# Will this change to a Trainium2 kernel pass its check?

The kernel runs 4 model parts in a row (moonenc, mixerb, ret350, qwenmoe) on the 8 cores of one Trainium2 chip. It is written with Tile and Bass and kept as a source tree under src/, which a build step joins into one file. The check builds it, runs it in the instruction-level simulator with the race detector on, and compares the outputs with a reference. The source before the change passes.

## The change

~~~diff
--- /dev/null
+++ b/src/common/early.py
@@ -0,0 +1,7 @@
+def take(k, reads=(), writes=()):
+    pool = k.nc.gpsimd
+    if reads:
+        pool.keepalive_nop([pool.lower_ap(x) for x in reads])
+    if writes:
+        pool.clobber_nop([pool.lower_ap(x) for x in writes])
+
--- a/src/mixerb/channels.py
+++ b/src/mixerb/channels.py
@@ -89,6 +89,6 @@
     mm.then_inc(s.pe, 1)
     nc.scalar.wait_ge(s.pe, pe + 1)
     nc.scalar.copy(t["y1"], ps).then_inc(s.act, 1)
-    done[s.pe, pe + 1] = [t["y1T"], t["y1U"], k.c["ident"], a.pairs[1][:]]
+    done[s.pe, pe + 1] = [t["y1U"], k.c["ident"], a.pairs[1][:]]
     done[s.act, act + 1] = [t["y1"], a.pairs[1][:]]
 
--- a/src/mixerb/run.py
+++ b/src/mixerb/run.py
@@ -1,4 +1,4 @@
-from src.common import exchange
+from src.common import early, exchange
 from src.mixerb import channels, load, tokens
 def prepare(k, t):
     load.owner_order(k, t)
@@ -9,6 +9,7 @@
     exchange.scatter(k, "chans", t["z_all"], t["z"], "R p (S c) -> S p R c")
 def up(k, t, done):
     channels.normed(k, k.ticks[2], t, done)
+    early.take(k, [t[n] for n in ("w_c0up", "w_c0down", "b_c0up", "b_c0down")], [t[n] for n in ("x2a", "x2b", "mhid", "y1T")])
     channels.up(k, k.ticks[0], k.ticks[2], t, done)
 def down(k, t, done):
     channels.down(k, k.ticks[1], k.ticks[0], t, done)
--- a/src/ret350/head.py
+++ b/src/ret350/head.py
@@ -17,19 +17,18 @@
         for b in range(NB):
             mm = nc.tensor.matmul(qps[:, j, 0:Q], parity(t["rw_q"], j)[:, b], t["hq"][:, b, :], start=b == 0, stop=b == NB - 1)
     mm.then_inc(s.pe, 1)
-    norms(k, s, t, vps[3])
     for c, ps in enumerate(vps):
-        if c == 3:
-            nc.tensor.wait_ge(s.dve, 12)
         for b in range(NB):
             lhs = t["hk"][:, b, c * 128 : c * 128 + 128]
             mm = nc.tensor.matmul(ps, lhs, t["rw_v"][:, b, :], start=b == 0, stop=b == NB - 1)
         mm.then_inc(s.pe, 1)
-        nc.scalar.wait_ge(s.pe, 4 + c)
+        nc.scalar.wait_ge(s.pe, 3 + c)
         nc.scalar.copy(t["vv"][:, c, :], ps).then_inc(s.act, 1)
-    turn(nc, s, t, kps, t["k2"], "k", TOKENS, 1, 12)
-    turn(nc, s, t, qps, t["q2"], "q", Q, 2, 18)
-    nc.tensor.wait_ge(s.dve, 24)
+    turn(nc, s, t, kps, t["k2"], "k", TOKENS, 1, 10)
+    turn(nc, s, t, qps, t["q2"], "q", Q, 2, 16)
+    nc.tensor.wait_ge(s.act, 3)
+    norms(k, s, t, vps[2])
+    nc.tensor.wait_ge(s.dve, 22)
     for c in range(4):
         ps = kps[:, c // 2, (c % 2) * Q : (c % 2) * Q + Q]
         for j in range(2):
@@ -57,11 +56,10 @@
     done[s.act, 4] = [t["vv"], a.pairs[0][:]]
     done[s.act, 6] = [t["th"], t["qrs"], a.pairs[2][:]]
     done[s.pool, 1] = [t["qms"], t["qrs"], k.c["minus_half"]]
-    done[s.pe, 3] = [t["ms_all"], t["msq"], k.c["ones32"]]
-    done[s.pe, 7] = [t["rw_v"], a.pairs[3][:], a.pairs[0][:]]
+    done[s.pe, 7] = [t["ms_all"], t["msq"], k.c["ones32"], t["rw_v"], a.pairs[3][:], a.pairs[0][:]]
     done[s.pe, 9] = [t["k2"], t["q2"], a.pairs[1][:]]
     done[s.pe, 11] = [*(t[n] for n in ("rw_k", "rw_q", "rw_g", "hk", "hq")), a.pairs[2][:]]
-    done[s.dve, 12] = [*(t[n] for n in ("hr_all", "ms_all", "msq", "qms")), k.c["cols"], a.pairs[0][:]]
+    done[s.dve, 24] = [*(t[n] for n in ("hr_all", "ms_all", "msq", "qms")), k.c["cols"], a.pairs[0][:]]
     tables = ("cos_k", "sin_k", "cos_q", "sin_q", "fade")
     done[s.dve, 28] = [*(t[n] for n in ("hk", "hq", "k2", "q2", "ta", "tb", "rp", "inv_k", *tables)), a.pairs[1][:]]
     done[s.dve, 30] = [t["sg"], t["th"], a.pairs[2][:]]
@@ -94,10 +92,10 @@
         lhs = t["msq"][:, u * 128 : u * 128 + 128]
         mm = nc.tensor.matmul(ps[:, 4 + u : 5 + u], lhs, one, start=False, stop=True, skip_group_check=True)
     mm.then_inc(s.pe, 1)
-    nc.vector.wait_ge(s.pe, 3)
+    nc.vector.wait_ge(s.pe, 7)
     nc.vector.reciprocal(t["inv_k"], ps[:, 0:4]).then_inc(s.dve, 1)
     nc.vector.tensor_scalar(t["qms"], ps[:, 4:6], 4.0, None, op0=ALU.mult).then_inc(s.dve, 1)
-    nc.gpsimd.wait_ge(s.dve, 12)
+    nc.gpsimd.wait_ge(s.dve, 24)
     norm.power(k, s, t["qrs"], t["qms"])
 def parity(w, j):
     return w.rearrange("p b (n two) -> p b two n", two=2)[:, :, j, :]
--- a/src/ret350/rows.py
+++ b/src/ret350/rows.py
@@ -13,5 +13,5 @@
     nc.vector.wait_ge(s.pe, pe + 1)
     nc.vector.tensor_scalar(t["ms"], ps, 1 / WIDTH, EPS_RMS, op0=ALU.mult, op1=ALU.add).then_inc(s.dve, 1)
     done[s.pe, pe + 1] = [t["sq"], k.c["ones"], a.pairs[0][:]]
-    done[s.dve, dve + 2] = [y1T, t["sq"], t["ms"], a.pairs[0][:]]
+    done[s.dve, dve + 2] = [t["sq"], t["ms"], a.pairs[0][:]]
 
~~~

## Review

The change adds src/common/early.py, moves norms in src/ret350/head.py and drops y1T from two done entries. This look asks which files make up src/.

~~~text
$ wc -l src/*
    1 src/NAME
  206 src/build.py
   44 src/common/arena.py
   29 src/common/columns.py
   27 src/common/consts.py
   46 src/common/exchange.py
   29 src/common/fold.py
   37 src/common/norm.py
   22 src/common/stream.py
    2 src/common/tables.py
   11 src/common/ticks.py
    7 src/common/transposes.py
   10 src/common/types.py
    9 src/common/warm.py
    8 src/main.py
   93 src/mixerb/channels.py
   14 src/mixerb/config.py
   24 src/mixerb/load.py
   41 src/mixerb/plan.py
   17 src/mixerb/rows.py
   16 src/mixerb/run.py
   33 src/mixerb/tokens.py
   58 src/moonenc/attention.py
   16 src/moonenc/config.py
   33 src/moonenc/ffn.py
   33 src/moonenc/load.py
   24 src/moonenc/normed.py
   19 src/moonenc/output.py
   55 src/moonenc/plan.py
   20 src/moonenc/qkv.py
   33 src/moonenc/run.py
   34 src/moonenc/turn.py
   70 src/qwenmoe/attention.py
   15 src/qwenmoe/config.py
   39 src/qwenmoe/load.py
   25 src/qwenmoe/output.py
   54 src/qwenmoe/plan.py
   46 src/qwenmoe/project.py
   16 src/qwenmoe/rows.py
   24 src/qwenmoe/run.py
   25 src/ret350/config.py
   77 src/ret350/ffn.py
  113 src/ret350/head.py
   68 src/ret350/load.py
   58 src/ret350/mix.py
   88 src/ret350/plan.py
   16 src/ret350/rows.py
   22 src/ret350/run.py
  131 src/schedule.py
 1938 total
~~~

The change moves norms behind the value matmuls in src/ret350/head.py and renumbers its waits. This look asks what the whole function and its order of increments are before the change.

~~~text
$ cat -n src/ret350/head.py | sed -n '1,80p'
1	from concourse import bass
2	from src.common import columns, norm
3	from src.common.types import ACT, ALU
4	from src.ret350.config import NB, OWN, Q, TOKENS
5	def emit(k, s, t, done):
6	    nc, a = k.nc, k.arena
7	    kps, qps = a.bank(1), a.bank(2)
8	    vps = [a.bank(3, 0), a.bank(3, 1), a.bank(0, 0), a.bank(0, 1)]
9	    spread(k, s, t)
10	    for b in range(NB):
11	        nc.tensor.wait_ge(s.dve, b + 1)
12	        for j in range(2):
13	            mm = nc.tensor.matmul(kps[:, j, :], parity(t["rw_k"], j)[:, b], t["hk"][:, b, :], start=b == 0, stop=b == NB - 1)
14	    mm.then_inc(s.pe, 1)
15	    nc.tensor.wait_ge(s.dve, 8)
16	    for j in range(2):
17	        for b in range(NB):
18	            mm = nc.tensor.matmul(qps[:, j, 0:Q], parity(t["rw_q"], j)[:, b], t["hq"][:, b, :], start=b == 0, stop=b == NB - 1)
19	    mm.then_inc(s.pe, 1)
20	    norms(k, s, t, vps[3])
21	    for c, ps in enumerate(vps):
22	        if c == 3:
23	            nc.tensor.wait_ge(s.dve, 12)
24	        for b in range(NB):
25	            lhs = t["hk"][:, b, c * 128 : c * 128 + 128]
26	            mm = nc.tensor.matmul(ps, lhs, t["rw_v"][:, b, :], start=b == 0, stop=b == NB - 1)
27	        mm.then_inc(s.pe, 1)
28	        nc.scalar.wait_ge(s.pe, 4 + c)
29	        nc.scalar.copy(t["vv"][:, c, :], ps).then_inc(s.act, 1)
30	    turn(nc, s, t, kps, t["k2"], "k", TOKENS, 1, 12)
31	    turn(nc, s, t, qps, t["q2"], "q", Q, 2, 18)
32	    nc.tensor.wait_ge(s.dve, 24)
33	    for c in range(4):
34	        ps = kps[:, c // 2, (c % 2) * Q : (c % 2) * Q + Q]
35	        for j in range(2):
36	            lhs = t["k2"][:, j, c * 128 : c * 128 + 128]
37	            mm = nc.tensor.matmul(ps, lhs, t["q2"][:, j, :], start=c % 2 == 0 and j == 0, stop=j == 1, skip_group_check=True)
38	        if c % 2 == 1:
39	            mm.then_inc(s.pe, 1)
40	    for u in range(2):
41	        for b in range(NB):
42	            lhs = t["hq"][:, b, u * 128 : u * 128 + 128]
43	            mm = nc.tensor.matmul(qps[:, u, :], lhs, t["rw_g"][:, b, :], start=b == 0, stop=b == NB - 1)
44	        mm.then_inc(s.pe, 1)
45	    for c in range(4):
46	        nc.vector.wait_ge(s.pe, 8 + c // 2)
47	        ps = kps[:, c // 2, (c % 2) * Q : (c % 2) * Q + Q]
48	        out, inv = t["rp"][:, c, :], t["inv_k"][:, c : c + 1]
49	        nc.vector.scalar_tensor_tensor(out, ps, inv, t["fade"][:, c, :], op0=ALU.mult, op1=ALU.mult).then_inc(s.dve, 1)
50	    for u in range(2):
51	        nc.scalar.wait_ge(s.pe, 10 + u)
52	        nc.scalar.wait_ge(s.pool, 1)
53	        nc.scalar.activation(t["th"][:, u, :], qps[:, u, :], ACT.Tanh, scale=t["qrs"][:, u : u + 1]).then_inc(s.act, 1)
54	        nc.vector.wait_ge(s.act, 5 + u)
55	        nc.vector.scalar_tensor_tensor(t["sg"][:, u, :], t["th"][:, u, :], 1.0, qps[:, u, :], op0=ALU.add, op1=ALU.mult).then_inc(s.dve, 1)
56	    done[s.act, 2] = [a.pairs[3][:]]
57	    done[s.act, 4] = [t["vv"], a.pairs[0][:]]
58	    done[s.act, 6] = [t["th"], t["qrs"], a.pairs[2][:]]
59	    done[s.pool, 1] = [t["qms"], t["qrs"], k.c["minus_half"]]
60	    done[s.pe, 3] = [t["ms_all"], t["msq"], k.c["ones32"]]
61	    done[s.pe, 7] = [t["rw_v"], a.pairs[3][:], a.pairs[0][:]]
62	    done[s.pe, 9] = [t["k2"], t["q2"], a.pairs[1][:]]
63	    done[s.pe, 11] = [*(t[n] for n in ("rw_k", "rw_q", "rw_g", "hk", "hq")), a.pairs[2][:]]
64	    done[s.dve, 12] = [*(t[n] for n in ("hr_all", "ms_all", "msq", "qms")), k.c["cols"], a.pairs[0][:]]
65	    tables = ("cos_k", "sin_k", "cos_q", "sin_q", "fade")
66	    done[s.dve, 28] = [*(t[n] for n in ("hk", "hq", "k2", "q2", "ta", "tb", "rp", "inv_k", *tables)), a.pairs[1][:]]
67	    done[s.dve, 30] = [t["sg"], t["th"], a.pairs[2][:]]
68	def spread(k, s, t):
69	    nc, gain = k.nc, columns.of(k, "r_a")
70	    src = t["hr_all"].rearrange("p r (b g) -> p b r g", b=NB)
71	    for b in range(NB):
72	        dst = t["hk"][:, b].rearrange("p (r g) -> p r g", g=OWN)
73	        if b < 2:
74	            nc.vector.tensor_copy(dst, src[:, b]).then_inc(s.dve, 1)
75	        else:
76	            nc.vector.tensor_scalar(dst, src[:, b], gain[:, b : b + 1], None, op0=ALU.mult).then_inc(s.dve, 1)
77	    by_core = t["hk"].rearrange("p b (r g) -> p b r g", g=OWN)
78	    dst = t["hq"].rearrange("p b (u r i) -> p u b r i", u=2, i=16)
79	    nc.vector.wait_ge(s.dve, NB)
80	    for u in range(2):
~~~

The first 80 lines show the old order: norms used bank(0, 1), and the fourth value matmul waited for dve 12. This look asks how norms, turn and their increments go on.

~~~text
$ cat -n src/ret350/head.py | sed -n '78,113p'
78	    dst = t["hq"].rearrange("p b (u r i) -> p u b r i", u=2, i=16)
79	    nc.vector.wait_ge(s.dve, NB)
80	    for u in range(2):
81	        at = bass.ds(k.half * 32 + 16 * u, 16)
82	        nc.vector.tensor_copy(dst[:, u], by_core[:, :, :, at]).then_inc(s.dve, 1)
83	    dst = t["msq"].rearrange("p (u r i) -> p u r i", u=2, i=16)
84	    for u in range(2):
85	        at = bass.ds(k.half * 32 + 16 * u, 16)
86	        nc.vector.tensor_copy(dst[:, u], t["ms_all"][:, :, at]).then_inc(s.dve, 1)
87	def norms(k, s, t, bank):
88	    nc, one = k.nc, k.c["ones32"][0:1, 0:1]
89	    keys, ps = t["ms_all"].rearrange("p r g -> p (r g)"), bank[:, 0:6]
90	    nc.tensor.wait_ge(s.dve, 10)
91	    for c in range(4):
92	        nc.tensor.matmul(ps[:, c : c + 1], keys[:, c * 128 : c * 128 + 128], one, start=c == 0, stop=True, skip_group_check=True)
93	    for u in range(2):
94	        lhs = t["msq"][:, u * 128 : u * 128 + 128]
95	        mm = nc.tensor.matmul(ps[:, 4 + u : 5 + u], lhs, one, start=False, stop=True, skip_group_check=True)
96	    mm.then_inc(s.pe, 1)
97	    nc.vector.wait_ge(s.pe, 3)
98	    nc.vector.reciprocal(t["inv_k"], ps[:, 0:4]).then_inc(s.dve, 1)
99	    nc.vector.tensor_scalar(t["qms"], ps[:, 4:6], 4.0, None, op0=ALU.mult).then_inc(s.dve, 1)
100	    nc.gpsimd.wait_ge(s.dve, 12)
101	    norm.power(k, s, t["qrs"], t["qms"])
102	def parity(w, j):
103	    return w.rearrange("p b (n two) -> p b two n", two=2)[:, :, j, :]
104	def turn(nc, s, t, ps, out, which, n, pe, dve):
105	    c, sn = t["cos_" + which], t["sin_" + which]
106	    ta, tb = t["ta"][:, 0:n], t["tb"][:, 0:n]
107	    nc.vector.wait_ge(s.pe, pe)
108	    for j, last in ((0, ALU.subtract), (1, ALU.add)):
109	        nc.vector.wait_ge(s.dve, dve + 3 * j)
110	        nc.vector.tensor_tensor(ta, ps[:, j, 0:n], c, op=ALU.mult).then_inc(s.dve, 1)
111	        nc.vector.tensor_tensor(tb, ps[:, 1 - j, 0:n], sn, op=ALU.mult).then_inc(s.dve, 1)
112	        nc.vector.wait_ge(s.dve, dve + 3 * j + 2)
113	        nc.vector.tensor_tensor(out[:, j, :], ta, tb, op=last).then_inc(s.dve, 1)
~~~

The done entries list tiles under semaphore values. This look asks what a section does with done.

~~~text
$ cat -n src/common/ticks.py | sed -n '1,11p'
1	from collections import namedtuple
2	from contextlib import contextmanager
3	Ticks = namedtuple("Ticks", "pe act dve pool")
4	SETS = 4
5	def alloc(tc):
6	    return [Ticks(*(tc.alloc_semaphore(f"{e}{i}") for e in Ticks._fields)) for i in range(SETS)]
7	@contextmanager
8	def section(k, name):
9	    done = {}
10	    with k.tc.tile_critical(name=name, done=done):
11	        yield done
~~~

The tile y1T is dropped from two done entries. This look asks for each use of y1T in the whole of src.

~~~text
$ grep -rnE 'y1T|keepalive_nop|clobber_nop' src
src/mixerb/plan.py:34:    t |= a.pack(arena.HAND, arena.HAND + 1664, [("y1T", [128, NB, MAIN], BF16), ("y1U", [128, NB, OWN - MAIN], BF16)])
src/mixerb/channels.py:75:    for n, at in (("y1T", slice(0, MAIN)), ("y1U", slice(MAIN, OWN))):
src/mixerb/channels.py:79:    done[s.dve, 1] = done[s.act, 1] = [t["y1T"]]
src/mixerb/channels.py:86:    for n, at in (("y1T", slice(0, MAIN)), ("y1U", slice(MAIN, OWN))):
src/mixerb/channels.py:92:    done[s.pe, pe + 1] = [t["y1T"], t["y1U"], k.c["ident"], a.pairs[1][:]]
src/schedule.py:97:            ret350.rows_out(k, rt, mx["y1T"], done)
src/schedule.py:99:        ret350.send_rows(k, rt, mx["y1T"])
src/schedule.py:109:        ret350.up(k, rt, mx["y1T"])
src/ret350/rows.py:3:def emit(k, s, y, t, y1T, done, first):
src/ret350/rows.py:5:    sq, ps = t["sq"][:, 0 : y1T.shape[1]], a.bank(0, 0)[0:1, 0:OWN]
src/ret350/rows.py:8:    nc.vector.tensor_tensor(sq, y1T, y1T, op=ALU.mult).then_inc(s.dve, 1)
src/ret350/rows.py:11:        mm = nc.tensor.matmul(ps, k.c["ones"][:, 0:1], sq[:, b % y1T.shape[1], :], start=b == 0, stop=b == RB - 1)
src/ret350/rows.py:16:    done[s.dve, dve + 2] = [y1T, t["sq"], t["ms"], a.pairs[0][:]]
src/ret350/run.py:3:def rows_out(k, t, y1T, done):
src/ret350/run.py:4:    rows.emit(k, k.ticks[2], k.ticks[1], t, y1T, done, first=(2, 9))
src/ret350/run.py:5:def send_rows(k, t, y1T):
src/ret350/run.py:6:    exchange.gather(k, "hr", t["hr_all"], y1T.rearrange("p b t -> p (b t)"), "R p f -> S p R f")
src/ret350/run.py:17:def up(k, t, y1T):
src/ret350/run.py:18:    ffn.up(k, k.ticks[1], t, y1T)
src/ret350/ffn.py:6:def up(k, s, t, y1T):
src/ret350/ffn.py:14:            nc.tensor.matmul(out, k.c["ident"], y1T[:, at, 0:OWN], start=first, stop=False, skip_group_check=True)
src/ret350/ffn.py:54:        done[s.pe, 5] = [y1T, *(t[n] for n in ("sel", "po0_all", "po1_all", "sq", "col", "hrT", "rw_up")), *(k.c[n] for n in ("ident", "ones", "zeros", "ones32")), *(a.pairs[i][:] for i in (1, 2, 3))]
~~~

keepalive_nop and clobber_nop occur nowhere in src before the change. ticks.section hands done to tile_critical. This look asks whether the pages in docs describe done, critical sections or the no-ops.

~~~text
$ grep -rnE 'tile_critical|keepalive|clobber|done=' docs
(library or docs, not printed)
~~~

In docs/trainium-docs/programming-models/02-tile.md the hits at lines 118 to 180 cover critical sections with done and the use of the no-ops. This look asks what done promises and what the section's entry waits for.

~~~text
$ cat -n docs/trainium-docs/programming-models/02-tile.md | sed -n '116,182p'
(library or docs, not printed)
~~~

Page 02-tile.md leaves the order among the instructions of one body to the kernel. Hazards: inv_k is now written at dve 23 and PE waits for 22; bank(0, 0) reuse; y1T released early. This look asks what docs say about order within one engine.

~~~text
$ grep -rnE '[Rr]ace detector|same.engine (RAW|hazard|depend)|(own|same) engine.{0,80}(wait|drain|race)|back-to-back.{0,80}(RAW|depend|drain)' docs
(library or docs, not printed)
~~~

The page of Tile gives the rules for bodies of sections. This look asks each use of inv_k in src/ret350, since the change moves its write.

~~~text
$ grep -rnE 'inv_k|"qms"|^NB|^Q |^RB|y2T"|OWN =|OWN,|NB,.*=' src/ret350
src/ret350/mix.py:25:    nc.vector.scalar_tensor_tensor(by_u[:, 2, :], t["qms"], EPS_LN / 4, by_u[:, 1, :], op0=ALU.mult, op1=ALU.add).then_inc(s.dve, 1)
src/ret350/mix.py:58:    done[s.dve, 11] = [k.c["stats"], mv, t["m"], t["sg"], t["mT"], t["po1"], t["qms"], *(p[:] for p in a.pairs)]
src/ret350/config.py:4:OWN = 64
src/ret350/config.py:8:Q = 256
src/ret350/config.py:9:RB = 8
src/ret350/config.py:10:NB = 6
src/ret350/rows.py:2:from src.ret350.config import EPS_RMS, OWN, RB, WIDTH
src/ret350/head.py:4:from src.ret350.config import NB, OWN, Q, TOKENS
src/ret350/head.py:48:        out, inv = t["rp"][:, c, :], t["inv_k"][:, c : c + 1]
src/ret350/head.py:59:    done[s.pool, 1] = [t["qms"], t["qrs"], k.c["minus_half"]]
src/ret350/head.py:64:    done[s.dve, 12] = [*(t[n] for n in ("hr_all", "ms_all", "msq", "qms")), k.c["cols"], a.pairs[0][:]]
src/ret350/head.py:66:    done[s.dve, 28] = [*(t[n] for n in ("hk", "hq", "k2", "q2", "ta", "tb", "rp", "inv_k", *tables)), a.pairs[1][:]]
src/ret350/head.py:98:    nc.vector.reciprocal(t["inv_k"], ps[:, 0:4]).then_inc(s.dve, 1)
src/ret350/head.py:99:    nc.vector.tensor_scalar(t["qms"], ps[:, 4:6], 4.0, None, op0=ALU.mult).then_inc(s.dve, 1)
src/ret350/head.py:101:    norm.power(k, s, t["qrs"], t["qms"])
src/ret350/plan.py:3:from src.ret350.config import FB, FF, HALF, NB, OWN, Q, QK, RB, TOKENS, V, WIDTH
src/ret350/plan.py:5:    ("inv_k", [128, 4], F32),
src/ret350/plan.py:6:    ("qms", [128, 2], F32),
src/ret350/plan.py:51:    ("col", [OWN, 2 + OWN], F32),
src/ret350/plan.py:73:    t |= a.pack(arena.HAND + 5248, arena.WORK, [("y2", [OWN, WIDTH], BF16)])
src/ret350/plan.py:86:    t |= a.pack(arena.HAND, arena.HAND + 1664, [("y2T", [128, RB, OWN], BF16)])
src/ret350/ffn.py:3:from src.ret350.config import EPS_RMS, FB, OWN, RB, WIDTH
src/ret350/ffn.py:65:        nc.vector.tensor_copy(t["y2T"][:, 4 * j : 4 * j + 4], x2[j]).then_inc(s.dve, 1)
src/ret350/ffn.py:67:    done[s.dve, 2] = [t["y2T"], k.arena.pairs[3][:]]
src/ret350/ffn.py:70:    ps = a.bank16(1, 0)[0:OWN, :]
src/ret350/ffn.py:72:        mm = nc.tensor.transpose(ps[:, b * 128 : b * 128 + 128], t["y2T"][:, b, :], k.c["ident"])
src/ret350/ffn.py:76:    done[s.pe, 1] = [t["y2T"], k.c["ident"], a.pairs[1][:]]
~~~

inv_k is written at src/ret350/head.py line 98 and read at line 49; y2T shares HAND with y1T and is written at src/ret350/ffn.py line 65. 04-gpsimd-engine.md line 145 mentions unwaited pairs on one engine. This look asks whether the vector pages say the same of Vector.

~~~text
$ grep -rnE 'unwaited|[Ii]n-order.{0,100}(pipelin|complet|overlap)|read.after.write|\bRAW\b|same engine|own semaphore|wait.{0,30}for its own' docs/trainium-docs/engines
(library or docs, not printed)
~~~

02-vector-engine.md line 325 says the DRAIN that follows each Vector operation by itself does not make a Vector read after a Vector write safe. This look asks what exactly the page says about a scalar operand like inv_k.

~~~text
$ cat -n docs/trainium-docs/engines/02-vector-engine.md | sed -n '321,331p'
(library or docs, not printed)
~~~

y2T is written at src/ret350/ffn.py line 65 over the bytes of y1T. This look asks whether the readers of y1T that lost their done entries are ordered before that write.

~~~text
$ cat -n src/ret350/ffn.py | sed -n '1,77p'
1	from src.common import columns, norm, warm
2	from src.common.types import ACT, ALU
3	from src.ret350.config import EPS_RMS, FB, OWN, RB, WIDTH
4	def banks(a):
5	    return [a.bank(3, j)[:, 0 : 4 * OWN].rearrange("p (b t) -> p b t", t=OWN) for j in range(2)]
6	def up(k, s, t, y1T):
7	    nc, a = k.nc, k.arena
8	    x2, ps = banks(a), a.bank(2, 0)
9	    gain = columns.of(k, "r_m")
10	    done = {}
11	    with k.tc.tile_critical(name="ret_up", done=done):
12	        for j, out, at in ((0, x2[0], slice(0, 4)), (1, x2[1][:, 0:2], slice(4, 6)), (1, x2[1][:, 2:4], slice(0, 2))):
13	            first = at.start != 0 or j == 0
14	            nc.tensor.matmul(out, k.c["ident"], y1T[:, at, 0:OWN], start=first, stop=False, skip_group_check=True)
15	        for u in range(2):
16	            for b in range(RB):
17	                part = t[f"po{u}_all"][:, b * 128 : b * 128 + 128]
18	                mm = nc.tensor.matmul(x2[b // 4][:, b % 4], part, t["sel"][:, u, :], start=False, stop=False, skip_group_check=True)
19	        mm.then_inc(s.pe, 1)
20	        nc.scalar.wait_ge(s.pe, 1)
21	        nc.vector.wait_ge(s.pe, 1)
22	        for i in range(2):
23	            if i == 1:
24	                nc.scalar.wait_ge(s.dve, 1)
25	                nc.vector.wait_ge(s.act, 1)
26	            at = slice(4 * i, 4 * i + 4)
27	            nc.scalar.activation(t["sq"][:, at], x2[i], ACT.Square).then_inc(s.act, 1)
28	            at = slice(4 - 4 * i, 8 - 4 * i)
29	            nc.vector.tensor_tensor(t["xg"][:, at], x2[1 - i], gain[:, at].unsqueeze(2).to_broadcast([128, 4, OWN]), op=ALU.mult).then_inc(s.dve, 1)
30	        warm.fill(k, 5, 1)
31	        nc.tensor.wait_ge(s.act, 2)
32	        norm.columns(k, s, ps, [t["sq"][:, b, :] for b in range(RB)], t["col"], 1 / WIDTH, EPS_RMS, 1, 2, 0, 1)
33	        nc.vector.wait_ge(s.pe, 3)
34	        for j in range(2):
35	            at = slice(4 * j, 4 * j + 4)
36	            each = ps[:, 0:OWN].unsqueeze(1).to_broadcast([128, 4, OWN])
37	            nc.vector.tensor_tensor(t["hrT"][:, at], t["xg"][:, at], each, op=ALU.mult).then_inc(s.dve, 1)
38	        warm.fill(k, 3, 1)
39	        nc.tensor.wait_ge(s.dve, 6)
40	        for g in range(2):
41	            ps = a.bank(1, g)
42	            for m in range(8 * g, 8 * g + 8):
43	                out = ps[:, (m % 8) * OWN : (m % 8) * OWN + OWN]
44	                for b in range(RB):
45	                    lhs = t["rw_up"][:, b, m * 128 : m * 128 + 128]
46	                    mm = nc.tensor.matmul(out, lhs, t["hrT"][:, b, :], start=m % 8 == 0 and b == 0, stop=b == RB - 1, skip_group_check=True)
47	            mm.then_inc(s.pe, 1)
48	            nc.scalar.wait_ge(s.pe, 4 + g)
49	            ps = ps.rearrange("p (m t) -> p m t", t=OWN)
50	            nc.scalar.activation(t["rhid"][:, 8 * g : 8 * g + 8, :], ps, ACT.Gelu_apprx_tanh).then_inc(s.act, 1)
51	        done[s.pool, 1] = [t["col"], k.c["minus_half"]]
52	        done[s.act, 2] = [t["sq"], a.pairs[3][:]]
53	        done[s.act, 4] = [t["rhid"], a.pairs[1][:]]
54	        done[s.pe, 5] = [y1T, *(t[n] for n in ("sel", "po0_all", "po1_all", "sq", "col", "hrT", "rw_up")), *(k.c[n] for n in ("ident", "ones", "zeros", "ones32")), *(a.pairs[i][:] for i in (1, 2, 3))]
55	        done[s.dve, 6] = [k.c["ident32"], *(t[n] for n in ("xg", "col", "hrT")), k.c["cols"], a.pairs[2][:], a.pairs[3][:]]
56	def down(k, s, t, done):
57	    nc, x2 = k.nc, banks(k.arena)
58	    for m in range(FB):
59	        for b in range(RB):
60	            lhs = t["rw_down"][:, m, b * 128 : b * 128 + 128]
61	            mm = nc.tensor.matmul(x2[b // 4][:, b % 4], lhs, t["rhid"][:, m, :], start=False, stop=m == FB - 1, skip_group_check=True)
62	    mm.then_inc(s.pe, 1)
63	    nc.vector.wait_ge(s.pe, 1)
64	    for j in range(2):
65	        nc.vector.tensor_copy(t["y2T"][:, 4 * j : 4 * j + 4], x2[j]).then_inc(s.dve, 1)
66	    done[s.pe, 1] = [t["rhid"], t["rw_down"], k.arena.pairs[3][:]]
67	    done[s.dve, 2] = [t["y2T"], k.arena.pairs[3][:]]
68	def rows(k, s, t, done):
69	    nc, a = k.nc, k.arena
70	    ps = a.bank16(1, 0)[0:OWN, :]
71	    for b in range(RB):
72	        mm = nc.tensor.transpose(ps[:, b * 128 : b * 128 + 128], t["y2T"][:, b, :], k.c["ident"])
73	    mm.then_inc(s.pe, 1)
74	    nc.vector.wait_ge(s.pe, 1)
75	    nc.vector.tensor_copy(t["y2"], ps).then_inc(s.dve, 1)
76	    done[s.pe, 1] = [t["y2T"], k.c["ident"], a.pairs[1][:]]
77	    done[s.dve, 1] = [t["y2"], a.pairs[1][:]]
~~~

02-vector-engine.md reports stale reads measured on trn2, in the default relaxed ordering mode, for two pairs of consecutive Vector operations with no semaphore between them (a reduced statistic taken as the next scalar operand, and a copy of the tail of a tile just written); a semaphore, one intervening Vector operation or forced strict ordering each removed them, and in raw Bass the kernel has to write the semaphore of a data dependency itself. src/ret350/ffn.py orders y2T behind PE. Does the check report inv_k?

## Verdict

1. The change moves norms behind both turns, drops y1T from two done entries and adds no-ops on Pool.
2. Counts: PE increments kps 1, qps 2, values 3 to 6, norms 7, matching waits 3 + c and 7. DVE reaches 6 + 2 + 2 = 10 in spread, 16 and 22 after the turns, 24 after norms.
3. PSUM: norms uses bank(0, 0); PE first waits for act 3, the copy of vps[2]. Closed.
4. y1T: y2T shares HAND (plan.py line 86). ffn.py line 65 writes it on DVE after PE's ffn matmuls. The reads that lost their entries stand ahead of those matmuls on PE, or on DVE with an increment that PE waits for ahead of them. Closed.
5. inv_k weighs most. Before, reciprocal was dve 11, and turn made DVE wait for dve 12 before line 49 read inv_k. Now reciprocal is dve 23. Line 49 waits for pe 8, behind which the highest count of s.dve that PE waits for is 22. DVE has no wait for 23 in between, and Tile adds none in a body. The vector page leaves the semaphore of a data dependency in raw Bass to the kernel; one operation, the write of qms, stands between, but the detector likely reports the unordered pair.
6. Outcome: data race on inv_k.

Forecast: data race.

## The check

~~~text
tile_stack_moonenc_mixerb_ret350_qwenmoe.py: 48 modules, 1786 lines
E   concourse.bass_interp.WorkerRaceCondition: Worker process crashed during simulation: 1 (exit code 1), 4 (exit code 1), 5 (exit code 1)
E   Worker 1 raised bass_rust.RaceCondition: Single-core race (core 0)
E   READ(timed_kernel/inv_k_171) without proper synchronization with prior op WRITE(timed_kernel/inv_k_171) which is DVE instruction #161, but this READ is only synchronized with DVE instructions through #160.
E   Prior Instruction I-2022 : DVE Reciprocal wait:S[pe2]>=48 out=[dt.float32@timed_kernel/inv_k_171_set:[[4, 128], [1, 4]]] in=[dt.float32@pair0_set:[[1024, 128], [1, 4]]]  update:S[dve2]++1 layer=timed_kernel
E   Current Instruction I-2048 : DVE TensorScalarPtr wait:S[pe2]>=49 out=[dt.bfloat16@timed_kernel/rp_211_set:[[1024, 128], [1, 256]]] in=[dt.float32@pair1_set:[[1024, 128], [1, 256]], dt.float32@timed_kernel/inv_k_171_set:[[4, 128], [1, 1]], dt.float32@timed_kernel/fade_192_set:[[1024, 128], [1, 256]]] op0=AluOpType.mult reverse0=False op1=AluOpType.mult reverse1=False apply_transpose=False is_tensor_scalar_addr=False is_scalar_tensor_tensor=True is_tensor_tensor_scan=False negate_second_output=False  update:S[dve2]++1 layer=timed_kernel
E   Prior WRITE AP: PhysicalAccessPattern(ap=[[4, 128], [1, 4]], offset=0, dtype=dt.float32, dynamic_ap_info=None, memref='timed_kernel/inv_k_171', memsetref='timed_kernel/inv_k_171_set', shape_register=None, bass_ap=None)
E   Current READ AP: PhysicalAccessPattern(ap=[[4, 128], [1, 1]], offset=0, dtype=dt.float32, dynamic_ap_info=None, memref='timed_kernel/inv_k_171', memsetref='timed_kernel/inv_k_171_set', shape_register=None, bass_ap=None)
E   Shadow view of prior WRITE:1347
E   Shadow view of current READ:1356
E   Prior Instruction Traceback:
E     File "test_sim_stack_moonenc_mixerb_ret350_qwenmoe.py", line 1161, in test_tile_stack_moonenc_mixerb_ret350_qwenmoe
E       _rtest()
E     File "test_sim_stack_moonenc_mixerb_ret350_qwenmoe.py", line 867, in test_tile_stack_moonenc_mixerb_ret350_qwenmoe
E       _ret = tile_stack_moonenc_mixerb_ret350_qwenmoe_kernel(tc, ins, outs)
E     File "src/main.py:8, in tile_stack_moonenc_mixerb_ret350_qwenmoe_kernel
E       schedule__run(tc, ins, outs)
E     File "src/schedule.py:104, in schedule__run
E       ret350_run__retain(k, rt)
E     File "src/ret350/run.py:13, in ret350_run__retain
E       ret350_head__emit(k, k.ticks[2], t, done)
E     File "src/ret350/head.py:30, in ret350_head__emit
E       ret350_head__norms(k, s, t, vps[2])
E     File "src/ret350/head.py:96, in ret350_head__norms
E       nc.vector.reciprocal(t["inv_k"], ps[:, 0:4]).then_inc(s.dve, 1)
E   Current Instruction Traceback:
E     File "test_sim_stack_moonenc_mixerb_ret350_qwenmoe.py", line 1161, in test_tile_stack_moonenc_mixerb_ret350_qwenmoe
E       _rtest()
E     File "test_sim_stack_moonenc_mixerb_ret350_qwenmoe.py", line 867, in test_tile_stack_moonenc_mixerb_ret350_qwenmoe
E       _ret = tile_stack_moonenc_mixerb_ret350_qwenmoe_kernel(tc, ins, outs)
E     File "src/main.py:8, in tile_stack_moonenc_mixerb_ret350_qwenmoe_kernel
E       schedule__run(tc, ins, outs)
E     File "src/schedule.py:104, in schedule__run
E       ret350_run__retain(k, rt)
E     File "src/ret350/run.py:13, in ret350_run__retain
E       ret350_head__emit(k, k.ticks[2], t, done)
E     File "src/ret350/head.py:48, in ret350_head__emit
E       nc.vector.scalar_tensor_tensor(out, ps, inv, t["fade"][:, c, :], op0=common_types__ALU.mult, op1=common_types__ALU.mult).then_inc(s.dve, 1)
E   caused by RuntimeError: in instruction I-2048: OpDebugInfo(OpDebugInfoData { op_name: None, tensorizer_id: None, filename: Some("tile_stack_moonenc_mixerb_ret350_qwenmoe.py"), lineno: Some(1483), bass_funcname: Some("ret350_head__emit"), kernel_name: Some("test_tile_stack_moonenc_mixerb_ret350_qwenmoe:timed_kernel"), 
E   (The other workers' errors are in this exception's `raised`, and on stderr.)
1 failed
~~~

## Finding the cause

The output answered the open question: the detector reports inv_k, written by DVE instruction 161 and read with order only through 160. Pool's no-ops remain undecided by it. Does a Vector wait for dve 23 before the rp loop let the check pass?

The detector names a DVE read of inv_k at src/ret350/head.py line 48 (changed tree) against the reciprocal at line 96 that writes it. The change moved norms behind both turns, so the counts on s.dve are 10 after spread, 16 and 22 after the turns, 23 for the reciprocal and 24 for qms. PE waits for 22 before the score matmuls, and between the reciprocal and the multiplications by inv_k DVE waits only for pe 8 and 9. None of these waits covers count 23. Before the change the reciprocal was count 11 and turn made DVE wait for dve 12, which covered it. Emitting norms after the turn calls took that cover away. Tile adds no wait between these two instructions of one body, so a DVE wait for 23 is tried.

~~~diff
--- a/src/ret350/head.py
+++ b/src/ret350/head.py
@@ -41,6 +41,7 @@
             lhs = t["hq"][:, b, u * 128 : u * 128 + 128]
             mm = nc.tensor.matmul(qps[:, u, :], lhs, t["rw_g"][:, b, :], start=b == 0, stop=b == NB - 1)
         mm.then_inc(s.pe, 1)
+    nc.vector.wait_ge(s.dve, 23)
     for c in range(4):
         nc.vector.wait_ge(s.pe, 8 + c // 2)
         ps = kps[:, c // 2, (c % 2) * Q : (c % 2) * Q + Q]
~~~

The race on inv_k should go away, as DVE waits for the reciprocal before its first read, and PE still starts the score matmuls at dve 22. The check likely passes; the remaining risk is the pair of no-ops on Pool in early.take, whose treatment by the detector is not known.

~~~text
tile_stack_moonenc_mixerb_ret350_qwenmoe.py: 48 modules, 1787 lines
Relative error of output 0 in the simulator: 4.227e-03
Relative error of output 1 in the simulator: 5.051e-03
Relative error of output 2 in the simulator: 7.279e-03
Relative error of output 3 in the simulator: 8.061e-03
1 passed
~~~

## Why

In src/ret350/head.py the change emits norms after both turn calls, so the reciprocal that writes inv_k becomes count 23 on s.dve, after 10 from spread and 6 from each turn. DVE then read inv_k behind a wait for pe 8, and the highest count of s.dve that PE had waited for by then was 22. The detector raised RaceCondition: the read was synchronized with DVE instructions only through #160, and the write was #161. With nc.vector.wait_ge(s.dve, 23) ahead of the rp loop and the rest of the change kept, the check passed. Before the change the reciprocal was count 11, and turn's DVE wait for 12 covered it. In these runs the DVE read of inv_k held where DVE itself first waited on s.dve for at least the reciprocal's count, and failed where no wait on s.dve ahead of it on DVE or PE went past 22.

Read before the verdict: src/ret350/head.py:1-80, src/ret350/head.py:78-113, src/common/ticks.py:1-11, docs/trainium-docs/programming-models/02-tile.md:116-182, docs/trainium-docs/engines/02-vector-engine.md:321-331, src/ret350/ffn.py:1-77.
